# Will this change to a Trainium2 kernel pass its check?

The kernel runs 3 model parts in a row (ditl, santa, persimmon) on the 8 cores of one Trainium2 chip. It is written with Tile and Bass and kept as a source tree under src/, which a build step joins into one file. The check builds it, runs it in the instruction-level simulator with the race detector on, and compares the outputs with a reference. The source before the change passes.

## The change

~~~diff
--- a/src/common/env.py
+++ b/src/common/env.py
@@ -5,6 +5,7 @@
         self.tc, self.nc, self.ins, self.outs, self.arena = tc, tc.nc, ins, outs, arena
         self.sems = [[tc.alloc_semaphore(f"{e}{i}") for e in ENGINES] for i in range(2)]
         self.stream = self.consts = self.pid = None
+        self.later = []
         self.y0_all = self.nc.dram_tensor("y0_all", [8, 128, 1024], BF16)
         self.y1 = [self.nc.dram_tensor(f"y1_{g}", [4, 8, 48, 512], BF16) for g in range(2)]
 
--- a/src/common/exchange.py
+++ b/src/common/exchange.py
@@ -22,7 +22,7 @@
         to = peers[rank]
         cc.remote_dma(dst[rank], src, remote_sem=cc.sems[slot], pid=to.peer_pid, routing_id=to.peer_routing_id, dma_engine_mask=to.peer_dma_mask)
         if rank == 0 and sends:
-            cc.wait_inc(cc.sems[slot], sends * sum(p.peer_dma_mask.bit_count() for p in peers), acquire=[whole])
+            cc.wait_inc(cc.sems[slot], sends * sum(p.peer_dma_mask.bit_count() for p in peers), acquire=whole if isinstance(whole, list) else [whole])
 def from_core_7(env, cc, slot, dst, src):
     for arm in env.tc.SwitchCoreId([mybir.EngineType.Pool], n=128):
         rank = arm.logical % CORES
--- a/src/santa/ffn.py
+++ b/src/santa/ffn.py
@@ -24,12 +24,12 @@
         env.stream.go(nc.tensor)
         s.free(s.pe, h2s, *ws)
         s.free(s.act, getattr(m, f"hid{g}{part}"), m.cols)
-def down(env, m, g, nb, between=None):
+def down(env, m, g, nb, i, between=None):
     nc, a, hids = env.nc, env.arena, [getattr(m, f"hid{g}{i}") for i in range(4)]
     part = getattr(m, f"part{g}{nb % (4, 3)[g]}")
     ws = [env.stream.get(f"b_down{j}") for j in range(4)]
-    with section(env, f"b_down{g}{nb}", nb % 2) as s:
-        groups = Groups(env, s, (6, 7) if nb % 2 == 0 else (7, 6))
+    with section(env, f"b_down{g}{nb}", i % 2) as s:
+        groups = Groups(env, s, (6, 7) if i % 2 == 0 else (7, 6))
         for t in range(3):
             def matmuls(bank):
                 for k in range(cfg.HID):
@@ -43,23 +43,27 @@
         s.free(s.pe, *hids, *ws)
         s.free(s.act, part)
     return part
-def add_up(env, m, g, nb, which, b, stats=None):
-    nc, a, fold, rows = env.nc, env.arena, env.consts.fold, slice(64 * (nb // 2), 64 * (nb // 2) + 48)
-    z, ps, cols = getattr(m, f"z{nb}"), env.arena.bank(b), slice(nb % 2 * 512, nb % 2 * 512 + 512)
-    y, x1 = (m.ya, m.yb)[nb % 2], (m.x10, m.x11)[g]
-    with section(env, f"b_sum{g}{nb}", which) as s:
+def add_up(env, m, g, nbs, which, b, stats=None, go=False):
+    nc, a, pair = env.nc, env.arena, nbs[0] % 2
+    fold, ps, cols = env.consts.fold[:].rearrange("p t f -> p (t f)"), a.bank(b), slice(512 * pair, 512 * pair + 512)
+    zs, y, x1 = [getattr(m, f"z{nb}") for nb in nbs], (m.ya, m.yb)[pair], (m.x10, m.x11)[g]
+    rows = slice(0, 128) if len(nbs) == 2 else slice(64 * (nbs[0] // 2), 64 * (nbs[0] // 2) + 64)
+    with section(env, f"b_sum{g}{nbs[0]}", which) as s:
         for t in range(3):
-            last = nc.tensor.matmul(ps[rows], fold[:, t, :], z[:, t, :], start=t == 0, stop=t == 2)
-        if g == 0 and nb == 3:
+            f = fold[:, 48 * t : min(48 * t + 64, 144)]
+            for nb, z in zip(nbs, zs):
+                at = 64 * (nb // 2)
+                last = nc.tensor.matmul(ps[at : at + f.shape[1]], f, z[:, t, :], start=t == 0 and nb == nbs[0], stop=t == 2, skip_group_check=True)
+        if go:
             env.stream.go(nc.tensor)
         nc.vector.wait_ge(s.pe.sem, s.pe.up(last))
         n = s.dve.up(nc.vector.tensor_tensor(out=y[rows], in0=ps[rows], in1=x1[rows, cols], op=ADD))
         s.free(s.dve, *a.banks(b))
         if stats is not None:
             nc.vector.wait_ge(s.dve.sem, n)
-            s.dve.up(nc.vector.bn_stats(out=stats[rows, 6 * (nb % 2) : 6 * (nb % 2) + 6], in_=y[rows]))
+            s.dve.up(nc.vector.bn_stats(out=stats[rows, 6 * pair : 6 * pair + 6], in_=y[rows]))
             s.free(s.dve, stats)
-        s.free(s.pe, z, fold)
+        s.free(s.pe, *zs, env.consts.fold)
         s.free(s.dve, y, x1)
-    return y[rows]
+    return [y[64 * (nb // 2) : 64 * (nb // 2) + 48] for nb in nbs]
 
--- a/src/santa/layer.py
+++ b/src/santa/layer.py
@@ -83,78 +83,74 @@
         ffn.up(env, m, 1, 3, env.b_up)
         env.stream.pause()
         out.add_bias(env, m, 0, 4)
-def down(env, cc, slot, g, nb, between=None, then=None):
+def down(env, cc, slot, g, nb, i, between=None, then=None):
     m = env.santa
-    part = ffn.down(env, m, g, nb, between)
+    part = ffn.down(env, m, g, nb, i, between)
     if then:
         then(env)
     exchange.scatter(cc, slot, getattr(m, f"z{nb}")[:], part[:], "R (S i) t f -> S (R i) t f", i=16)
     env.stream.sent(part)
-def add_up(env, cc, slot, g, nb, which, b=None, later=None, sends=1):
-    m, dst, whole = env.santa, env.y1[g][nb], env.y1[g][nb - sends + 1 : nb + 1] if sends > 1 else env.y1[g][nb]
-    y = ffn.add_up(env, m, g, nb, which, 4 + nb % 2 if b is None else b, env.persimmon.work if g else None)
-    send = lambda: exchange.to_core_0(env, cc, slot, [dst[r] for r in range(8)], y, whole, sends)
-    send() if later is None else later.append(send)
+def add_up(env, cc, slot, g, nbs, which, b, later=None, go=False):
+    for i, (nb, y) in enumerate(zip(nbs, ffn.add_up(env, env.santa, g, nbs, which, b, env.persimmon.work if g else None, go))):
+        n = len(nbs) if i == len(nbs) - 1 else 0
+        send = lambda cc, nb=nb, y=y, n=n: exchange.to_core_0(env, cc, slot, [env.y1[g][nb][r] for r in range(8)], y, [env.y1[g][k] for k in nbs], n)
+        send(cc) if later is None else later.append(send)
 def store(env, g, nb):
     cols = slice(nb * 512, (nb + 1) * 512)
     with exchange.on_core_0(env):
         env.nc.sync.dma_start(out=env.outs[1][384 * g : 384 * g + 384, cols].rearrange("(r i) f -> r i f", i=48), in_=env.y1[g][nb])
 def block_1(env):
     tc, m, stream = env.tc, env.santa, env.stream
-    landing = [m.z0[:], m.z1[:], m.z2[:], m.z3[:], env.y1[1][0:2]]
-    with tc.collective(replica_groups=ALL, shared_outs=landing, sems=6) as cc:
-        for nb in range(4):
-            down(env, cc, nb, 1, nb)
-            ditl.store(env, nb)
-            if nb:
-                persimmon.load_projection(env, nb - 1)
-            if nb > 1:
-                add_up(env, cc, 2 + nb, 1, nb - 2, nb % 2)
-def block_0(env):
-    tc, m, c, stream, later = env.tc, env.santa, env.persimmon, env.stream, []
-    with tc.collective(replica_groups=ALL, shared_outs=[c.hs[:], c.xr[:], env.y1[1][2:4], m.z0[:]], sems=5) as cc:
+    with tc.collective(replica_groups=ALL, shared_outs=[m.z0[:], m.z1[:], m.z2[:], m.z3[:]], sems=4) as cc:
+        for i, nb in enumerate(out.ORDER):
+            down(env, cc, i, 1, nb, i)
+            ditl.store(env, i)
+            if i:
+                persimmon.load_projection(env, i - 1)
         ffn.up(env, m, 0, 0, env.b_up)
         stream.pause()
         ditl.store(env, 4)
+        add_up(env, None, 1, 1, (0, 2), 1, 6, env.later)
+        add_up(env, None, 2, 1, (1, 3), 0, 7, env.later)
+def block_0(env):
+    tc, m, c, stream = env.tc, env.santa, env.persimmon, env.stream
+    with tc.collective(replica_groups=ALL, shared_outs=[c.hs[:], c.xr[:], env.y1[1][:, :, :, :], m.z0[:]], sems=5) as cc:
+        ffn.up(env, m, 0, 1, env.b_up, persimmon.level(env))
+        for send in env.later:
+            send(cc)
+        stream.pause()
         ditl.store(env, 5)
-        add_up(env, cc, 1, 1, 2, 1, 6, later)
-        ffn.up(env, m, 0, 1, env.b_up)
+        persimmon.load_values(env, (0,))
+        persimmon.norm(env)
+        persimmon.share(env, cc, 0, 4)
+        ffn.up(env, m, 0, 2, env.b_up)
         stream.pause()
-        persimmon.load_values(env, (0,))
         store(env, 1, 0)
-        add_up(env, cc, 2, 1, 3, 0, 7, later)
-        ffn.up(env, m, 0, 2, env.b_up, persimmon.level(env))
-        for send in later:
-            send()
+        store(env, 1, 2)
+        ffn.up(env, m, 0, 3, env.b_up)
         stream.pause()
         store(env, 1, 1)
-        persimmon.norm(env)
-        persimmon.share(env, cc, 0, 4)
-        ffn.up(env, m, 0, 3, env.b_up)
-        stream.pause()
-        store(env, 1, 2)
-        down(env, cc, 3, 0, 0, persimmon.project(env), persimmon.rotate)
+        down(env, cc, 3, 0, 0, 0, persimmon.project(env), persimmon.rotate)
         store(env, 1, 3)
         persimmon.load_values(env, (1, 2))
     landing = [m.z1[:], m.z2[:], m.z3[:], c.mixes[:], c.ys[:], env.y1[0][:, :, :, :]]
     with tc.collective(replica_groups=ALL, shared_outs=landing, sems=8) as cc:
-        down(env, cc, 0, 0, 1, persimmon.score(env))
+        down(env, cc, 0, 0, 2, 1, persimmon.score(env))
         persimmon.load_output(env)
         persimmon.maxima(env)
-        down(env, cc, 1, 0, 2, persimmon.exponents(env))
-        add_up(env, cc, 4, 0, 0, 1, sends=0)
-        down(env, cc, 2, 0, 3, persimmon.weigh(env))
+        down(env, cc, 1, 0, 1, 2, persimmon.exponents(env))
+        down(env, cc, 2, 0, 3, 3, persimmon.weigh(env))
         persimmon.weigh_rest(env)
         persimmon.mix(env, cc, 3)
-        add_up(env, cc, 4, 0, 1, 0, sends=2)
-        add_up(env, cc, 5, 0, 2, 1)
-        add_up(env, cc, 6, 0, 3, 0)
+        add_up(env, cc, 4, 0, (0, 2), 0, 4)
+        add_up(env, cc, 5, 0, (1,), 1, 5)
+        add_up(env, cc, 6, 0, (3,), 0, 4, go=True)
         warm.up(env, 5, 3, 1)
         persimmon.output(env, cc, 7)
         store(env, 0, 0)
+        store(env, 0, 2)
         stream.pause()
         store(env, 0, 1)
-        store(env, 0, 2)
         store(env, 0, 3)
         stream.close()
         persimmon.finish(env)
~~~

## Review

The change reorders the down blocks, pairs sums in PSUM and widens row slices. Where do the tiles z0 to z3, ya, yb, x10, x11, fold, work, the y1 tensors and ORDER get placed, written and read across src?

~~~text
$ grep -rnE '\bz[0-3]\b|"z|\bya\b|\byb\b|x10|x11|fold|ORDER|y1\b|\.work|"work|later' src
src/ditl/layer.py:28:    landing = [m.z0[:], m.z1[:], m.xs0[:], m.xs1[:], m.mixes[:]]
src/ditl/layer.py:34:        exchange.gather(cc, 0, m.z0[:], m.part0[:], "R i f -> S R (i f)")
src/ditl/layer.py:39:        qkv.fold(env, m, 1)
src/ditl/layer.py:52:        exchange.gather(cc, 3, m.z1[:], m.part1[:], "R i f -> S R (i f)")
src/ditl/plan.py:7:    "work": ([128, 64], F32, A + 8 * KB),
src/ditl/plan.py:45:    "z0": ([8, 2048], BF16, A + 84 * KB),
src/ditl/plan.py:46:    "z1": ([8, 4096], BF16, A + 88 * KB),
src/ditl/mod.py:36:            last = nc.tensor.matmul(ps[:, 8 * h + k : 8 * h + k + 1], m.z0[:, 1024 * h + k : 1024 * h + 1024 : 8], c.ones[0:8, 0:1], start=True, stop=True)
src/ditl/mod.py:41:    nc, c, n, z = env.nc, env.consts, TILES[1], m.z1
src/ditl/mod.py:59:            nc.tensor.matmul(bank, c.ones[0:8, :], m.z1[:, cols], start=True, stop=False)
src/ditl/mod.py:63:        s.free(s.pe, m.z1, m.bgate, c.ones, *a.banks(4, 5))
src/ditl/ln.py:10:            norm.stats(nc, s, m.x[:, i * 512 : (i + 1) * 512], m.work, i)
src/ditl/ln.py:11:        ready = norm.normalise(nc, s, m.xn[:], norm.chunks(m.x), m.work, 2, cfg.EPS, c.minus_half, c.power0)[-1]
src/ditl/ln.py:19:        s.free(s.dve, m.x, m.xn, m.work, m.xt, c.power0, *a.banks(0, 2))
src/ditl/ln.py:25:    ready = norm.normalise(nc, s, m.xn[:], norm.chunks(m.x1), m.work, 3, cfg.EPS, c.minus_half, c.power1, idle=idle)
src/ditl/ffn.py:5:from src.santa import fold
src/ditl/ffn.py:32:    nc, a, c, work = env.nc, env.arena, env.consts, env.santa.work
src/ditl/ffn.py:33:    fold.weights(env, env.santa)
src/ditl/qkv.py:14:def fold(env, m, which):
src/ditl/qkv.py:16:    with section(env, "a_fold", which) as s:
src/ditl/qkv.py:40:        s.free(s.pe, w, m.z0, m.sh, m.b3, c.ones, *a.banks(6))
src/ditl/out.py:25:            norm.stats(nc, s, m.x1[:, cols], m.work, i)
src/ditl/out.py:27:        s.free(s.dve, m.tmp, m.x, m.x1, m.gate0, m.work, *a.banks(0, 6))
src/ditl/out.py:33:        s.free(s.dve, m.x1, m.xn, m.work, m.cols, m.h2, c.power1, *a.banks(2))
src/common/consts.py:14:    "fold": ([P, 3, 48], BF16, 3168),
src/common/consts.py:42:    nc.gpsimd.memset(c.fold[:], 0.0)
src/common/consts.py:52:        nc.vector.tensor_copy(c.fold[:, t, 16 * t : 16 * t + 16], c.sixteen[:])
src/common/env.py:9:        self.y1 = [self.nc.dram_tensor(f"y1_{g}", [4, 8, 48, 512], BF16) for g in range(2)]
src/santa/layer.py:7:from src.santa import attention, ffn, fold, ln, out, plan, qkv, weights
src/santa/layer.py:10:    env.pack_b = fold.load(env, env.santa)
src/santa/layer.py:15:    fold.bias(env, m)
src/santa/layer.py:19:    nb = out.ORDER[i]
src/santa/layer.py:20:    zs = [getattr(m, f"zo{g}{n}")[:] for n in out.ORDER[i - 1 : i + 1]] if i % 2 else None
src/santa/layer.py:21:    exchange.scatter(cc, slot + i // 2, getattr(m, f"zo{g}{nb}")[:], getattr(m, f"po{g}{nb}")[:], "R (S i) t f -> S (R i) t f", i=16, wait=i % 2 == 1, acquire=zs)
src/santa/layer.py:24:    landing = [m.xs0[:], m.xs1[:], m.kvs[:]] + [getattr(m, f"zo1{n}")[:] for n in range(4)]
src/santa/layer.py:30:        fold.bias_out(env, m)
src/santa/layer.py:40:        qkv.later(env, m)
src/santa/layer.py:46:    landing = [getattr(m, f"zo0{n}")[:] for n in range(4)] + [m.h2s1[:], m.h2s0[:], env.y0_all[:, :, :]]
src/santa/layer.py:91:    exchange.scatter(cc, slot, getattr(m, f"z{nb}")[:], part[:], "R (S i) t f -> S (R i) t f", i=16)
src/santa/layer.py:93:def add_up(env, cc, slot, g, nb, which, b=None, later=None, sends=1):
(91 lines in all)
~~~

The grep showed consts.fold as 128 by 3 by 48 in consts.py line 14 and y1 in env.py line 9, yet its list was cut before plan.py of santa and out.py appeared. What does src/santa/layer.py do around the changed functions, in order, from the attention sums through block_0?

~~~text
$ cat -n src/santa/layer.py | sed -n '44,123p'
44	    at = {name: env.pack_b.at[name][0] for name in env.pack_b.at}
45	    env.b_up, gains = at["b_up"], (at["g_m"], at["b_m"])
46	    landing = [getattr(m, f"zo0{n}")[:] for n in range(4)] + [m.h2s1[:], m.h2s0[:], env.y0_all[:, :, :]]
47	    with tc.collective(replica_groups=ALL, shared_outs=landing, sems=5) as cc:
48	        rest, one, two = out.Products(env, m, 0, (1, 3, 6, 7)), ln.Second(env, m, 1, c.power3), ln.Second(env, m, 0, c.power4)
49	        out.products(env, rest, 3, 1)
50	        out.sums(env, m, 1, 0, x, 0)
51	        out.products(env, rest, 3, 1)
52	        with section(env, "b_ln2", 0) as s:
53	            out.add(env, m, s, 1, 1, x)
54	            one.spread(s)
55	            turns = iter((2, 2, 2, 0))
56	            one.level(s, lambda: rest.run(s, next(turns), dve=False))
57	            env.nc.tensor.wait_ge(s.dve.sem, s.dve.n)
58	            one.turn(s, gains)
59	        exchange.gather(cc, 2, m.h2s1[:], m.h21[:], "R p k i -> S p R k i")
60	        env.stream.behind(m.h21)
61	        weights.down(env, (0, 1))
62	        persimmon.coefficients(env)
63	        persimmon.turn_keys(env, range(12), 0)
64	        out.add_bias(env, m, 1, 6, hold_pool=True)
65	        for i in range(4):
66	            give(cc, 0, m, 0, i)
67	        env.stream.behind(*(getattr(m, f"po0{n}") for n in range(4)))
68	        weights.down(env, (2, 3))
69	        ffn.up(env, m, 1, 0, env.b_up)
70	        env.stream.pause()
71	        ffn.up(env, m, 1, 1, env.b_up)
72	        env.stream.pause()
73	        out.sums(env, m, 0, 0, x, 0)
74	        ditl.finish(env, cc, 4)
75	        with section(env, "b_ln2b", 1) as s:
76	            out.add(env, m, s, 0, 1, x)
77	            two.spread(s)
78	        ffn.up(env, m, 1, 2, env.b_up, two.level)
79	        env.stream.pause()
80	        with section(env, "b_ln2c", 1) as s:
81	            two.turn(s, gains)
82	        exchange.gather(cc, 3, m.h2s0[:], m.h20[:], "R p k i -> S p R k i")
83	        ffn.up(env, m, 1, 3, env.b_up)
84	        env.stream.pause()
85	        out.add_bias(env, m, 0, 4)
86	def down(env, cc, slot, g, nb, between=None, then=None):
87	    m = env.santa
88	    part = ffn.down(env, m, g, nb, between)
89	    if then:
90	        then(env)
91	    exchange.scatter(cc, slot, getattr(m, f"z{nb}")[:], part[:], "R (S i) t f -> S (R i) t f", i=16)
92	    env.stream.sent(part)
93	def add_up(env, cc, slot, g, nb, which, b=None, later=None, sends=1):
94	    m, dst, whole = env.santa, env.y1[g][nb], env.y1[g][nb - sends + 1 : nb + 1] if sends > 1 else env.y1[g][nb]
95	    y = ffn.add_up(env, m, g, nb, which, 4 + nb % 2 if b is None else b, env.persimmon.work if g else None)
96	    send = lambda: exchange.to_core_0(env, cc, slot, [dst[r] for r in range(8)], y, whole, sends)
97	    send() if later is None else later.append(send)
98	def store(env, g, nb):
99	    cols = slice(nb * 512, (nb + 1) * 512)
100	    with exchange.on_core_0(env):
101	        env.nc.sync.dma_start(out=env.outs[1][384 * g : 384 * g + 384, cols].rearrange("(r i) f -> r i f", i=48), in_=env.y1[g][nb])
102	def block_1(env):
103	    tc, m, stream = env.tc, env.santa, env.stream
104	    landing = [m.z0[:], m.z1[:], m.z2[:], m.z3[:], env.y1[1][0:2]]
105	    with tc.collective(replica_groups=ALL, shared_outs=landing, sems=6) as cc:
106	        for nb in range(4):
107	            down(env, cc, nb, 1, nb)
108	            ditl.store(env, nb)
109	            if nb:
110	                persimmon.load_projection(env, nb - 1)
111	            if nb > 1:
112	                add_up(env, cc, 2 + nb, 1, nb - 2, nb % 2)
113	def block_0(env):
114	    tc, m, c, stream, later = env.tc, env.santa, env.persimmon, env.stream, []
115	    with tc.collective(replica_groups=ALL, shared_outs=[c.hs[:], c.xr[:], env.y1[1][2:4], m.z0[:]], sems=5) as cc:
116	        ffn.up(env, m, 0, 0, env.b_up)
117	        stream.pause()
118	        ditl.store(env, 4)
119	        ditl.store(env, 5)
120	        add_up(env, cc, 1, 1, 2, 1, 6, later)
121	        ffn.up(env, m, 0, 1, env.b_up)
122	        stream.pause()
123	        persimmon.load_values(env, (0,))
~~~

The grep output ended inside src/santa/layer.py, so it did not show where the santa tiles lie in memory. At which offsets does src/santa/plan.py put z0 to z3, ya, yb, x10, x11 and the parts, and which of them share bytes?

~~~text
$ cat -n src/santa/plan.py | sed -n '1,80p'
1	from src.common.types import BF16, F32, KB
2	A = 4 * KB
3	T = A + 196 * KB
4	SLOTS = [A + (100 + 8 * i) * KB for i in range(12)]
5	TABLE = {
6	    "wf": ([128, 8, 512], BF16, A + 44 * KB),
7	    "ga": ([128, 2, 2, 8], BF16, A + 58 * KB + 512),
8	    "ga32": ([128, 2, 2, 8], F32, A + 58 * KB + 576),
9	    "fold": ([128, 2, 256], F32, A + 59 * KB),
10	    "rows": ([44, 128], BF16, A + 43 * KB),
11	    "cols": ([128, 44], F32, T + 6688),
12	    "bias": ([128, 4], F32, T + 6880),
13	    "work": ([128, 64], F32, A + 8 * KB),
14	    "brow": ([128, 1024], BF16, A),
15	    "xn": ([128, 1024], BF16, A + 6 * KB),
16	    "xt": ([128, 2, 8, 48], BF16, A + 40 * KB),
17	    "xs0": ([128, 8, 8, 48], BF16, A + 12 * KB),
18	    "xs1": ([128, 8, 8, 48], BF16, A + 18 * KB),
19	    "kv": ([128, 2, 96], BF16, A + 42 * KB),
20	    "kvs": ([128, 8, 2, 96], BF16, A + 64 * KB),
21	    "q": ([128, 2, 768], BF16, A + 28 * KB),
22	    "kt": ([128, 768], BF16, A + 31 * KB),
23	    "vt": ([128, 768], BF16, A + 32 * KB + 512),
24	    "v": ([128, 6, 128], BF16, A + 34 * KB),
25	    "p": ([128, 3, 768], BF16, A + 18 * KB),
26	    "pt": ([128, 2, 768], BF16, A + 24 * KB),
27	    "mixq": ([128, 2, 128], BF16, A + 52 * KB),
28	    "nm": ([128, 12], F32, A + 52 * KB + 512),
29	    "sums": ([128, 12], F32, A + 52 * KB + 576),
30	    "rec": ([128, 12], F32, A + 52 * KB + 640),
31	    "mix0": ([128, 2, 384], BF16, A + 3 * KB + 512),
32	    "mix1": ([128, 2, 384], BF16, A + 2 * KB),
33	    "pairs32": ([128, 128], F32, A + 27 * KB),
34	    "pairs16": ([128, 128], BF16, A + 27 * KB + 512),
35	    **{f"po1{i}": ([128, 3, 512], BF16, SLOTS[5 + i // 2] + i % 2 * 3 * KB) for i in range(4)},
36	    **{f"po0{i}": ([128, 3, 512], BF16, A + (18, 21, 28, 31)[i] * KB) for i in range(4)},
37	    **{f"zo{g}{i}": ([128, 3, 512], BF16, SLOTS[8 + 2 * g + i // 2] + i % 2 * 3 * KB) for g in range(2) for i in range(4)},
38	    "x11": ([128, 1024], F32, A + 12 * KB),
39	    "x10": ([128, 1024], F32, A + 16 * KB),
40	    "xn21": ([128, 1024], BF16, A + 36 * KB),
41	    "xn20": ([128, 1024], BF16, A + 2 * KB),
42	    "h21": ([128, 16, 48], BF16, A + 24 * KB),
43	    "h20": ([128, 16, 48], BF16, A + 25 * KB + 512),
44	    "h2s1": ([128, 8, 16, 48], BF16, A + 40 * KB),
45	    "h2s0": ([128, 8, 16, 48], BF16, A + 52 * KB),
46	    **{f"hid{g}{i}": ([128, 2, 384], BF16, A + (28 + 6 * g) * KB + 1536 * i) for g in range(2) for i in range(4)},
47	    **{f"part1{i}": ([128, 3, 512], BF16, (A + 20 * KB, SLOTS[11], SLOTS[11] + 3 * KB)[i]) for i in range(3)},
48	    **{f"part0{i}": ([128, 3, 512], BF16, A + (52 + 3 * i) * KB) for i in range(4)},
49	    **{f"z{i}": ([128, 3, 512], BF16, A + (64 + 3 * i) * KB) for i in range(4)},
50	    "ya": ([128, 512], BF16, A + 5 * KB),
51	    "yb": ([128, 512], BF16, A + 6 * KB),
52	}
~~~

plan.py puts ya at A+5 KB, yb at A+6 KB, x11 at A+12 KB, x10 at A+16 KB, z0 to z3 from A+64 KB. Hazards so far: unwritten x1 rows 48 to 63 and 112 to 127, start=False on rows 64 to 127, section semaphores, bank 4 to 7 reuse, late sends of ya and yb. How do the sections in src/santa/ffn.py wait, free and use banks?

~~~text
$ cat -n src/santa/ffn.py | sed -n '1,66p'
1	from src.common.groups import Groups
2	from src.common.section import section
3	from src.common.types import ACT, ADD
4	from src.santa import config as cfg
5	def gelu(env, m, s, g, n, bank, bias):
6	    out = getattr(m, f"hid{g}{n // 2}")[:, n % 2, :].rearrange("p (t s i) -> p s t i", t=3, s=8)
7	    return env.nc.scalar.activation(out, bank[:, 0:384].rearrange("p (s t i) -> p s t i", s=8, t=3), ACT.Gelu_apprx_tanh, bias=m.cols[:, bias + n : bias + n + 1])
8	def up(env, m, g, part, bias, between=None):
9	    nc, a, h2s = env.nc, env.arena, (m.h2s0, m.h2s1)[g]
10	    ws = [env.stream.get(f"b_up{j}") for j in range(4)]
11	    with section(env, f"b_up{g}{part}", part % 2) as s:
12	        groups = Groups(env, s, (4, 5))
13	        for n in (2 * part, 2 * part + 1):
14	            def matmuls(bank):
15	                for k in range(cfg.KT):
16	                    last = nc.tensor.matmul(bank[:, 0:384], ws[k // 4][:, k % 4, n * 128 : (n + 1) * 128], h2s[:, :, k, :], start=k == 0, stop=k == cfg.KT - 1)
17	                return last
18	            groups.run(matmuls, (nc.scalar, s.act, lambda bank: [gelu(env, m, s, g, n, bank, bias)]))
19	            s.free(s.act, a.psum[4 + n % 2])
20	            if between and n % 2 == 0:
21	                between(s)
22	        if g == 0 and part == 3:
23	            nc.scalar.preload_act_table(ACT.Exp)
24	        env.stream.go(nc.tensor)
25	        s.free(s.pe, h2s, *ws)
26	        s.free(s.act, getattr(m, f"hid{g}{part}"), m.cols)
27	def down(env, m, g, nb, between=None):
28	    nc, a, hids = env.nc, env.arena, [getattr(m, f"hid{g}{i}") for i in range(4)]
29	    part = getattr(m, f"part{g}{nb % (4, 3)[g]}")
30	    ws = [env.stream.get(f"b_down{j}") for j in range(4)]
31	    with section(env, f"b_down{g}{nb}", nb % 2) as s:
32	        groups = Groups(env, s, (6, 7) if nb % 2 == 0 else (7, 6))
33	        for t in range(3):
34	            def matmuls(bank):
35	                for k in range(cfg.HID):
36	                    last = nc.tensor.matmul(bank, hids[k // 2][:, k % 2, t * 128 : (t + 1) * 128], ws[k // 2][:, k % 2, nb * 512 : (nb + 1) * 512], start=k == 0, stop=k == cfg.HID - 1)
37	                return last
38	            groups.run(matmuls, (nc.scalar, s.act, lambda bank: [nc.scalar.copy(part[:, t, :], bank)]))
39	            if between:
40	                between(s, t)
41	            s.free(s.act, a.psum[groups.banks[t % 2]])
42	        env.stream.go(nc.tensor)
43	        s.free(s.pe, *hids, *ws)
44	        s.free(s.act, part)
45	    return part
46	def add_up(env, m, g, nb, which, b, stats=None):
47	    nc, a, fold, rows = env.nc, env.arena, env.consts.fold, slice(64 * (nb // 2), 64 * (nb // 2) + 48)
48	    z, ps, cols = getattr(m, f"z{nb}"), env.arena.bank(b), slice(nb % 2 * 512, nb % 2 * 512 + 512)
49	    y, x1 = (m.ya, m.yb)[nb % 2], (m.x10, m.x11)[g]
50	    with section(env, f"b_sum{g}{nb}", which) as s:
51	        for t in range(3):
52	            last = nc.tensor.matmul(ps[rows], fold[:, t, :], z[:, t, :], start=t == 0, stop=t == 2)
53	        if g == 0 and nb == 3:
54	            env.stream.go(nc.tensor)
55	        nc.vector.wait_ge(s.pe.sem, s.pe.up(last))
56	        n = s.dve.up(nc.vector.tensor_tensor(out=y[rows], in0=ps[rows], in1=x1[rows, cols], op=ADD))
57	        s.free(s.dve, *a.banks(b))
58	        if stats is not None:
59	            nc.vector.wait_ge(s.dve.sem, n)
60	            s.dve.up(nc.vector.bn_stats(out=stats[rows, 6 * (nb % 2) : 6 * (nb % 2) + 6], in_=y[rows]))
61	            s.free(s.dve, stats)
62	        s.free(s.pe, z, fold)
63	        s.free(s.dve, y, x1)
64	    return y[rows]
~~~

ffn.py showed up on banks 4 and 5, down on 6 and 7, and old sums on 48-row slices whose every first matmul had start set. Section parity, level and norm stay undecided. Which section indices, banks and frees do the functions in src/persimmon/layer.py use?

~~~text
$ grep -rnE 'def |section\(|bank|free\(|work|\.ya|\.yb|exchange\.|m\.x1|x10|x11' src/persimmon/layer.py
4:def load(env):
7:def coefficients(env):
8:    for t in (env.santa.ya, env.santa.yb, env.persimmon.work):
12:def turn_keys(env, ns, which):
14:def load_projection(env, i):
16:def load_values(env, js):
18:def load_output(env):
20:def level(env):
22:    return lambda s: ln.level(env, env.persimmon, s, (m.ya, m.yb), m.pairs32)
23:def norm(env):
25:def share(env, cc, slot, slot2):
26:    m, ys = env.persimmon, (env.santa.ya, env.santa.yb)
27:    exchange.from_core_7(env, cc, slot, m.hs[:], lambda r: m.h[:])
28:    exchange.from_core_7(env, cc, slot2, m.xr[:], lambda r: ys[r // 2 % 2][64 * (r // 4) : 64 * (r // 4) + 48, (r % 2) * 256 : (r % 2 + 1) * 256])
29:def project(env):
31:def rotate(env):
34:def score(env):
35:    def step(s, t):
41:def maxima(env):
43:def exponents(env):
45:def weigh(env):
47:    def step(s, t):
51:def weigh_rest(env):
53:def mix(env, cc, slot):
54:    exchange.gather(cc, slot, env.persimmon.mixes[:], env.persimmon.mix[:], "R p k t -> S p R k t")
55:def output(env, cc, slot):
58:    exchange.to_core_0(env, cc, slot, [m.ys[:, r, :] for r in range(8)], m.y[:], m.ys[:])
59:def finish(env):
60:    with exchange.on_core_0(env):
~~~

The grep listed the functions of src/persimmon/layer.py but its sections and banks lie in other files, and line 8 loops over ya, yb and work. What does line 8 onward do to these tiles?

~~~text
$ cat -n src/persimmon/layer.py | sed -n '1,62p'
1	from src.common import consts, exchange
2	from src.persimmon import keys, ln, out, plan, prepare, proj, scores, softmax, values, weights
3	from src.persimmon import rotate as turns
4	def load(env):
5	    m = env.persimmon = env.arena.table("c", plan.TABLE)
6	    prepare.load(env, m)
7	def coefficients(env):
8	    for t in (env.santa.ya, env.santa.yb, env.persimmon.work):
9	        env.nc.gpsimd.memset(t[:], 1.0)
10	    prepare.coefficients(env, env.persimmon)
11	    consts.ready_pool(env)
12	def turn_keys(env, ns, which):
13	    keys.turn(env, env.persimmon, ns, which)
14	def load_projection(env, i):
15	    weights.projection(env, i)
16	def load_values(env, js):
17	    weights.values(env, js)
18	def load_output(env):
19	    weights.out(env)
20	def level(env):
21	    m = env.santa
22	    return lambda s: ln.level(env, env.persimmon, s, (m.ya, m.yb), m.pairs32)
23	def norm(env):
24	    ln.run(env, env.persimmon)
25	def share(env, cc, slot, slot2):
26	    m, ys = env.persimmon, (env.santa.ya, env.santa.yb)
27	    exchange.from_core_7(env, cc, slot, m.hs[:], lambda r: m.h[:])
28	    exchange.from_core_7(env, cc, slot2, m.xr[:], lambda r: ys[r // 2 % 2][64 * (r // 4) : 64 * (r // 4) + 48, (r % 2) * 256 : (r % 2 + 1) * 256])
29	def project(env):
30	    return lambda s, t: proj.run(env, env.persimmon, s) if t == 0 else None
31	def rotate(env):
32	    turns.run(env, env.persimmon)
33	    out.base(env, env.persimmon)
34	def score(env):
35	    def step(s, t):
36	        if t == 1:
37	            turns.place(env, env.persimmon, s)
38	        for j in ((), (0,), (1, 2))[t]:
39	            scores.part(env, env.persimmon, s, j)
40	    return step
41	def maxima(env):
42	    softmax.maxima(env, env.persimmon)
43	def exponents(env):
44	    return lambda s, t: softmax.exponents(env, env.persimmon, s) if t == 0 else None
45	def weigh(env):
46	    softmax.spread(env, env.persimmon)
47	    def step(s, t):
48	        m = env.persimmon
49	        values.sums(env, m, s) if t == 0 else values.part(env, m, s, t - 1)
50	    return step
51	def weigh_rest(env):
52	    values.finish(env, env.persimmon)
53	def mix(env, cc, slot):
54	    exchange.gather(cc, slot, env.persimmon.mixes[:], env.persimmon.mix[:], "R p k t -> S p R k t")
55	def output(env, cc, slot):
56	    m = env.persimmon
57	    out.run(env, m)
58	    exchange.to_core_0(env, cc, slot, [m.ys[:, r, :] for r in range(8)], m.y[:], m.ys[:])
59	def finish(env):
60	    with exchange.on_core_0(env):
61	        env.nc.sync.dma_start(out=env.outs[2][:, :], in_=env.persimmon.ys[:].rearrange("p r f -> p (r f)"))
~~~

Lines 8 and 9 fill ya, yb and work with 1.0 once on Pool, so their rows 48 to 63 were defined before; line 28 sends 48-row slices. The widened add now reads rows 48 to 63 and 112 to 127 of x10 and x11. What is ORDER, and which rows does out.py write in those tiles?

~~~text
$ cat -n src/santa/out.py | sed -n '1,80p'
1	from src.common import bias
2	from src.common.section import section
3	from src.common.types import ADD
4	ORDER = (0, 2, 1, 3)
5	def load(env, m):
6	    halves = [env.ins[name][h : h + 1024] for name in ("santa_b_o", "santa_b_down") for h in (0, 1024)]
7	    bias.load(env.nc.sync, m.brow, halves)
8	def build(env, m):
9	    nc, c = env.nc, env.consts
10	    for lo in (0, 64):
11	        rows = slice(lo, lo + 64)
12	        wide = lambda t: t[rows, rows].unsqueeze(1).broadcast_to([64, 2, 64])
13	        nc.vector.tensor_scalar_mul(m.pairs32[rows].rearrange("p (b f) -> p b f", b=2), wide(c.ident32), 0.5)
14	        nc.vector.tensor_copy(m.pairs16[rows].rearrange("p (b f) -> p b f", b=2), wide(c.ident))
15	class Products:
16	    def __init__(self, env, m, g, banks):
17	        self.env, self.m, self.g, self.banks, self.at, self.busy = env, m, g, banks, 0, {}
18	    def run(self, s, n, dve=True):
19	        nc, m, g, w, mix = self.env.nc, self.m, self.g, self.env.stream.get("b_o"), (self.m.mix0, self.m.mix1)[self.g]
20	        for _ in range(n):
21	            nb, j, b = ORDER[self.at // 3], self.at % 3, self.banks[self.at % len(self.banks)]
22	            count, value, before = self.busy.get(b, (None, 0, None))
23	            if before is s:
24	                nc.tensor.wait_ge(count.sem, value)
25	            bank, part = self.env.arena.bank(b), getattr(m, f"po{g}{nb}")
26	            for h in range(2):
27	                last = nc.tensor.matmul(bank, mix[:, h, 128 * j : 128 * j + 128], w[:, h, 512 * nb : 512 * nb + 512], start=h == 0, stop=h == 1)
28	            eng, count, copy = ((nc.scalar, s.act, nc.scalar.copy), (nc.vector, s.dve, nc.vector.tensor_copy))[self.at % 2 and dve]
29	            eng.wait_ge(s.pe.sem, s.pe.up(last))
30	            self.busy[b] = (count, count.up(copy(part[:, j, :], bank)), s)
31	            s.free(count, part, self.env.arena.psum[b])
32	            self.at += 1
33	        s.free(s.pe, mix, w)
34	def products(env, p, n, which):
35	    with section(env, "b_out", which) as s:
36	        p.run(s, n)
37	def add(env, m, s, g, pair, x):
38	    nc, c, b = env.nc, env.consts, 4 + 2 * (1 - g) + pair
39	    ps, own, cols = env.arena.bank(b), slice(64 * g, 64 * g + 64), slice(512 * pair, 512 * pair + 512)
40	    nc.tensor.matmul(ps, m.pairs16[own], x[own, cols], start=True, stop=False, skip_group_check=True)
41	    halves = [(h, slice(64 * h, 64 * h + 48)) for h in range(2)]
42	    for h, rows in halves:
43	        nc.tensor.matmul(ps[rows], c.ones[32 * h : 32 * h + 1, 0:48], m.brow[32 * h : 32 * h + 1, cols], start=False, stop=False, skip_group_check=True)
44	    zs = [getattr(m, f"zo{g}{pair + 2 * h}") for h in range(2)]
45	    for t in range(3):
46	        for h, rows in halves:
47	            last = nc.tensor.matmul(ps[rows], c.fold[:, t, :], zs[h][:, t, :], start=False, stop=t == 2, skip_group_check=True)
48	    nc.vector.wait_ge(s.pe.sem, s.pe.up(last))
49	    n = s.dve.up(nc.vector.bn_stats(out=work(m, g)[:, 6 * pair : 6 * pair + 6], in_=ps))
50	    nc.scalar.wait_ge(s.dve.sem, n)
51	    x1 = (m.x10, m.x11)[g]
52	    s.act.up(nc.scalar.copy(x1[:, cols], ps))
53	    s.free(s.pe, m.pairs16, x, m.brow, c.ones, c.fold, *zs)
54	    s.free(s.dve, m.work)
55	    s.free(s.act, x1, *env.arena.banks(b))
56	def work(m, g):
57	    return m.work[:, 32 * g : 32 * g + 32]
58	def sums(env, m, g, pair, x, which):
59	    with section(env, "b_x1", which) as s:
60	        add(env, m, s, g, pair, x)
61	def add_bias(env, m, g, first, hold_pool=False):
62	    nc, a, c, x1 = env.nc, env.arena, env.consts, (m.x10, m.x11)[g]
63	    with section(env, "b_bd", 0) as s:
64	        for pair in range(2):
65	            b, cols = first + pair, slice(512 * pair, 512 * pair + 512)
66	            for h in range(2):
67	                p = slice(64 + 32 * h, 65 + 32 * h)
68	                last = nc.tensor.matmul(a.bank(b)[64 * h : 64 * h + 64], c.ones[p, 0:64], m.brow[p, cols], start=True, stop=True)
69	            nc.vector.wait_ge(s.pe.sem, s.pe.up(last))
70	            s.dve.up(nc.vector.tensor_tensor(out=x1[:, cols], in0=a.bank(b), in1=x1[:, cols], op=ADD))
71	            s.free(s.dve, *a.banks(b))
72	        if hold_pool:
73	            nc.gpsimd.wait_ge(s.pe.sem, s.pe.n)
74	        s.free(s.pe, m.brow, c.ones)
75	        s.free(s.dve, x1)
~~~

out.py line 52 copies all 128 rows of a bank into x1 and line 70 rewrites all of them, so the widened rows are written; ORDER is (0, 2, 1, 3). Line 40 shows a start over 128 rows before partial ones. What do the library stubs and docs say that start clears: the rows written, or the whole bank?

~~~text
$ grep -rnE 'start=(True|False)|zero.?region|has_written|pending.?zero|skip_group_check|start flag|`start`' docs
(library or docs, not printed)
~~~

The docs grep pointed to docs/trainium-docs/memories/02-psum.md lines 105 to 173 and answered that start=True clears the bank's has_written bits just in the written quadrants of 32 partitions, so under a start on rows 0 to 63, rows 64 to 127 keep whatever bits were set before. When stale bits meet start=False with the group check skipped, does the simulator add silently or stop?

~~~text
$ cat -n docs/trainium-docs/memories/02-psum.md | sed -n '124,174p'
(library or docs, not printed)
~~~

By lines 161, 166, 169 and 173 of the PSUM page, with the check skipped, a start=False matmul adds onto those elements whose bit is still set, and no group check raises; by line 170 such an add raises if another tensor wrote those bytes last. Which PSUM tensors do arena.bank and banks return?

~~~text
$ grep -rnE 'psum|def |bank|which|wait_ge|clear|dispatch|alloc_' src/common/arena.py
5:    def __init__(self, nc, stack):
10:        pairs = [nc.alloc_psum_tensor(f"pair{i}", [P, 2, BANK], F32) for i in range(2)]
11:        self.psum = [pairs[0], pairs[0], pairs[1], pairs[1], *(nc.alloc_psum_tensor(f"bank{i}", [P, 1, BANK], F32) for i in range(4, 8))]
12:    def place(self, name, shape, dtype, at):
17:        return self.nc.alloc_sbuf_tensor_at(name, list(shape), dtype, offset=self.base + at)
18:    def table(self, layer, rows):
23:    def bank(self, i, n=1):
24:        return self.psum[i][:, :, :] if n == 2 else self.psum[i][:, i % 2 if i < 4 else 0, :]
25:    def banks(self, *which):
26:        return list({id(self.psum[i]): self.psum[i] for i in which}.values())
~~~

arena.py lines 11 and 24 give one tensor per bank from 4 to 7, so down and the sums write the same tensor, and nothing raises for a foreign writer. What does src/common/section.py, imported by ffn.py, do with its semaphores and cross-section order when two sections in a row share an index?

~~~text
$ cat -n src/common/section.py | sed -n '1,60p'
1	from contextlib import contextmanager
2	ENGINES = ("pe", "act", "dve", "pool", "sp")
3	class Count:
4	    def __init__(self, sem):
5	        self.sem, self.n = sem, 0
6	    def up(self, inst, by=1):
7	        inst.then_inc(self.sem, by)
8	        self.n += by
9	        return self.n
10	class Section:
11	    def __init__(self, sems, done):
12	        self.done = done
13	        for name, sem in zip(ENGINES, sems):
14	            setattr(self, name, Count(sem))
15	    def free(self, count, *tensors, at=None):
16	        self.done.setdefault((count.sem, count.n if at is None else at), []).extend(t[:] for t in tensors)
17	@contextmanager
18	def section(env, name, which=0):
19	    done = {}
20	    s = Section(env.sems[which], done)
21	    with env.tc.tile_critical(name=name, done=done):
22	        yield s
23	        for e in ENGINES:
24	            c = getattr(s, e)
25	            if c.n:
26	                done.setdefault((c.sem, c.n), [])
~~~

section.py wraps each body in tile_critical and hands Tile a done map of counts to tensors; its lines do not show how a repeated index is cleared, so that stays open, though old down(2) and sum(0) shared index 0. How does exchange.py count and acquire the late sends now that whole can be a list?

~~~text
$ cat -n src/common/exchange.py | sed -n '1,45p'
1	from contextlib import contextmanager
2	from concourse import mybir
3	from concourse.replica_groups import get_cc_xor_peer_info
4	from src.common.types import CORES
5	class Due:
6	    total = {}
7	def _land(cc, slot, inc, wait, acquire, sources=()):
8	    key = (id(cc), slot)
9	    Due.total[key] = Due.total.get(key, 0) + inc
10	    if wait:
11	        cc.wait_inc(cc.sems[slot], Due.total.pop(key), acquire=acquire if isinstance(acquire, list) else [acquire], acquire_for_writing=list(sources))
12	def gather(cc, slot, dst, src, pattern, wait=True, acquire=None):
13	    inc = cc.remote_dma_broadcast_einops(dst, src, remote_sem=cc.sems[slot], repeat=pattern)
14	    _land(cc, slot, inc, wait, dst if acquire is None else acquire)
15	def scatter(cc, slot, dst, src, pattern, wait=True, acquire=None, **sizes):
16	    inc = cc.remote_dma_broadcast_einops(dst, src, remote_sem=cc.sems[slot], rearrange=pattern, sizes=sizes or None)
17	    _land(cc, slot, inc, wait, dst if acquire is None else acquire)
18	def to_core_0(env, cc, slot, dst, src, whole, sends=1):
19	    for arm in env.tc.SwitchCoreId([mybir.EngineType.Pool], n=128):
20	        rank = arm.logical % CORES
21	        peers = [get_cc_xor_peer_info(arm.logical - rank + r, r, node_id_4=arm.node_id_4) for r in range(CORES)]
22	        to = peers[rank]
23	        cc.remote_dma(dst[rank], src, remote_sem=cc.sems[slot], pid=to.peer_pid, routing_id=to.peer_routing_id, dma_engine_mask=to.peer_dma_mask)
24	        if rank == 0 and sends:
25	            cc.wait_inc(cc.sems[slot], sends * sum(p.peer_dma_mask.bit_count() for p in peers), acquire=[whole])
26	def from_core_7(env, cc, slot, dst, src):
27	    for arm in env.tc.SwitchCoreId([mybir.EngineType.Pool], n=128):
28	        rank = arm.logical % CORES
29	        peers = [get_cc_xor_peer_info(arm.logical - rank + 7, 7 ^ r, node_id_4=arm.node_id_4) for r in range(CORES)]
30	        for r, to in enumerate(peers if rank == 7 else ()):
31	            cc.remote_dma(dst, src(r), remote_sem=cc.sems[slot], pid=to.peer_pid, routing_id=to.peer_routing_id, dma_engine_mask=to.peer_dma_mask)
32	        cc.wait_inc(cc.sems[slot], peers[rank].peer_dma_mask.bit_count(), acquire=[dst])
33	@contextmanager
34	def on_core_0(env):
35	    with env.tc.If(env.pid == 0):
36	        yield
~~~

exchange.py lines 18 to 25 show the paired sends counting together: none waited for with n=0, then n=2 waited on the same slot, so the counts agree; Tile's treatment of the acquire list and repeated section indices was not read and stays open. The check is to show whether the stale accumulation on rows 64 to 127 decides.

## Verdict

1. The change sums two z tiles in one PSUM bank, z0 or z1 on rows 0 to 63 and z2 or z3 on rows 64 to 127, and sets start just for t == 0 and nb == nbs[0]. The old ffn.py line 52 set start at t == 0 for each nb.
2. 02-psum.md lines 126, 127 and 166: start clears has_written bits in the bank for the quadrants written. In a pair, the t == 0 matmul for nbs[0] writes 64 rows, quadrants 0 and 1. Quadrants 2 and 3 are not cleared.
3. block_1 sums in banks 6 and 7. down (ffn.py lines 32 to 38) wrote those banks last on 128 rows and 512 columns, setting the bits; ffn.up(0, 0) uses 4 and 5 (line 12). So the first z2 and z3 matmuls add onto old down products. skip_group_check silences the check (line 169), and arena.py lines 11 and 24 give the same tensor, so line 170 does not raise.
4. y for nb 2 and 3 is wrong, hence outs[1], and likely the norm fed by ya and yb.
5. Closed: x1 rows 48 to 63 and 112 to 127 are written (out.py lines 52, 70); the three windows keep consts.fold within its 144 columns; send counts agree (exchange.py line 25).
6. Open: Tile's clearing of repeated section indices, the order of late sends, banks 4 and 5 against src/persimmon, and the stream. These weigh less than step 3.

Forecast: wrong values.

## The check

~~~text
tile_stack_ditl_santa_persimmon.py: 50 modules, 2004 lines
Relative error of output 0 in the simulator: 2.409e-03
Relative error of output 1 in the simulator: 2.286e-01
Relative error of output 2 in the simulator: 1.207e-01
E   AssertionError: relative error 2.285925e-01 > 2e-2 in output 1
E   assert 0.22859253026281515 < 0.02
1 failed
~~~

## Finding the cause

The run failed on values alone: output 1 has relative error 0.2286 against 0.02, output 0 passed at 0.0024, and output 2 printed 0.1207. Which matmuls in the changed src/santa carry skip_group_check, and does the sum's line in ffn.py stand there once, as in the change?

~~~text
$ grep -rnE 'skip_group_check|start=' src/santa
src/santa/fold.py:34:                    last = nc.tensor.matmul(ps[:, i : i + 1], w, m.ga[:, 1, h, k : k + 1], start=h + k == 0, stop=h * k == 7)
src/santa/attention.py:19:            last = nc.tensor.matmul(bank[:, : hi - lo], q, m.kt[:, lo:hi], start=True, stop=hi < n)
src/santa/attention.py:20:        last = nc.tensor.matmul(bank[:, n - 128 - lo : n - lo], c.ident[:], c.causal_t[:], start=False, stop=True)
src/santa/attention.py:46:            last = nc.tensor.matmul(bank, m.pt[:, i % 2, j * 128 : (j + 1) * 128], m.v[:, j, :], start=j == 0, stop=j == t)
src/santa/ffn.py:16:                    last = nc.tensor.matmul(bank[:, 0:384], ws[k // 4][:, k % 4, n * 128 : (n + 1) * 128], h2s[:, :, k, :], start=k == 0, stop=k == cfg.KT - 1)
src/santa/ffn.py:36:                    last = nc.tensor.matmul(bank, hids[k // 2][:, k % 2, t * 128 : (t + 1) * 128], ws[k // 2][:, k % 2, nb * 512 : (nb + 1) * 512], start=k == 0, stop=k == cfg.HID - 1)
src/santa/ffn.py:56:                last = nc.tensor.matmul(ps[at : at + f.shape[1]], f, z[:, t, :], start=t == 0 and nb == nbs[0], stop=t == 2, skip_group_check=True)
src/santa/qkv.py:10:                last = nc.tensor.matmul(ps, m.wf[:, k, 256 + 128 * i : 384 + 128 * i], m.xt[:, :, k, :], start=k == 0, stop=k == 7)
src/santa/qkv.py:23:        last = nc.tensor.matmul(bank, m.wf[:, k, h * 128 : (h + 1) * 128], xs[:, :, k, :], start=k == 0, stop=k == 7)
src/santa/out.py:27:                last = nc.tensor.matmul(bank, mix[:, h, 128 * j : 128 * j + 128], w[:, h, 512 * nb : 512 * nb + 512], start=h == 0, stop=h == 1)
src/santa/out.py:40:    nc.tensor.matmul(ps, m.pairs16[own], x[own, cols], start=True, stop=False, skip_group_check=True)
src/santa/out.py:43:        nc.tensor.matmul(ps[rows], c.ones[32 * h : 32 * h + 1, 0:48], m.brow[32 * h : 32 * h + 1, cols], start=False, stop=False, skip_group_check=True)
src/santa/out.py:47:            last = nc.tensor.matmul(ps[rows], c.fold[:, t, :], zs[h][:, t, :], start=False, stop=t == 2, skip_group_check=True)
src/santa/out.py:68:                last = nc.tensor.matmul(a.bank(b)[64 * h : 64 * h + 64], c.ones[p, 0:64], m.brow[p, cols], start=True, stop=True)
~~~

The grep shows ffn.py line 56 once, as in the change, and out.py line 40 as the other style, where one start covers all 128 rows before the partial matmuls. The patch gives each z tile its own start in its own quadrants; does the check then pass for outputs 1 and 2?

The message names output 1, relative error 0.2286 against a limit of 0.02. In ffn.py line 56 the change sets start only for t == 0 and nb == nbs[0]. For the pairs (0, 2) and (1, 3) that matmul writes rows 0 to 63, and start clears has_written only in the quadrants written, 0 and 1. The first matmul of z2 or z3 on rows 64 to 127 has start False. In block_1, down has last written banks 6 and 7 over all rows (line 36) and left the bits set there, so old down products are added to the sums; skip_group_check keeps this silent. In block_0 the pair (0, 2) in bank 4 has the same missing start, likely over the output of ffn.up. The values wrong in ya and yb likely also feed output 2.

~~~diff
--- a/src/santa/ffn.py
+++ b/src/santa/ffn.py
@@ -53,7 +53,7 @@
             f = fold[:, 48 * t : min(48 * t + 64, 144)]
             for nb, z in zip(nbs, zs):
                 at = 64 * (nb // 2)
-                last = nc.tensor.matmul(ps[at : at + f.shape[1]], f, z[:, t, :], start=t == 0 and nb == nbs[0], stop=t == 2, skip_group_check=True)
+                last = nc.tensor.matmul(ps[at : at + f.shape[1]], f, z[:, t, :], start=t == 0, stop=t == 2, skip_group_check=True)
         if go:
             env.stream.go(nc.tensor)
         nc.vector.wait_ge(s.pe.sem, s.pe.up(last))
~~~

The check likely passes: each half of a bank then starts from cleared bits in its own two quadrants, the pairing and the order of the change stay as they are, and outputs 1 and 2 likely fall below the limit of 0.02.

~~~text
tile_stack_ditl_santa_persimmon.py: 50 modules, 2004 lines
Relative error of output 0 in the simulator: 2.409e-03
Relative error of output 1 in the simulator: 4.862e-03
Relative error of output 2 in the simulator: 5.115e-03
1 passed
~~~

## Why

In src/santa/ffn.py, add_up summed z0 with z2, or z1 with z3, in one PSUM bank, but start was set only for the pair's first tile, on rows 0 to 63. For TRN2, docs/trainium-docs/memories/02-psum.md says that a start=True matmul clears the has_written bits of the 2 KiB bank where its output begins, on the 32-partition quadrants it writes. In block_1, down had left banks 6 and 7 with set bits, so z2 and z3 were added to old products. Output 1 had error 0.2286; with start at t == 0 for each tile, the only edit, it had 0.0049. The runs do not isolate whether bank 4 contributed. In these runs add_up's sums held when each z tile's t == 0 matmul had start, and failed when a pair's second tile lacked it.

Read before the verdict: src/santa/layer.py:44-123, src/santa/plan.py:1-80, src/santa/ffn.py:1-66, src/persimmon/layer.py:1-62, src/santa/out.py:1-80, docs/trainium-docs/memories/02-psum.md:124-174, src/common/section.py:1-60, src/common/exchange.py:1-45.
